# Will this change to a Trainium2 kernel pass its check?

The kernel runs 3 model parts in a row (fnetl, yuan, dsdec) on the 8 cores of one Trainium2 chip. It is written with Tile and Bass and kept as a source tree under src/, which a build step joins into one file. The check builds it, runs it in the instruction-level simulator with the race detector on, and compares the outputs with a reference. The source before the change passes.

## The change

~~~diff
--- a/src/fnetl/stage_norm.py
+++ b/src/fnetl/stage_norm.py
@@ -12,7 +12,7 @@
             fold.start(kit, part, residual[part])
         kit.warm(s, 3, 5)
         full = [fold.receive(kit, s, part, part) for part in range(2)]
-        kit.stream.feed(16, after=(pe, full[1]))
+        kit.stream.feed(8.5, after=(pe, full[1]))
         sums = [a.bank(6, 80), a.bank(7, 80)]
         count, rate = norm.centered(kit, full, [a.bank(0, 320), a.bank(1, 320)], sums, vec(kit, "fnetl_g_b0"))
         act.hold(nc.vector, count)
--- a/src/schedule.py
+++ b/src/schedule.py
@@ -60,16 +60,17 @@
     stage_queries.run(kit)
     send(scatter_tokens(a["QS"][:], a["GQ"][:]))
     stage_cache.turn_sequence(kit, 2)
-    stage_finish.run(kit, 0)
     stage_attend.run(kit)
     send(*(scatter_rows(a["CTX"][32 * b : 32 * b + 16, :], a["GC"][8 * b : 8 * b + 8]) for b in range(3)))
-    stage_finish.run(kit, 1)
+    stage_finish.run(kit, 0)
     stage_out.run(kit)
     y1 = a["Y1G"]
     rows = [to_root(a[f"Y1R{h}"][:40, :], y1[:], lambda r, h=h: y1[:, r, h, :]) for h in range(2)]
-    send(gather(flat(a["OS"]), a["GO"][:]), *rows)
+    send(gather(flat(a["OS"]), a["GO"][:]), rows[0])
+    stage_finish.run(kit, 1)
     dsdec_ffn.run(kit)
-    send(*(to_root(flat(a[f"FS{part}"]), a[f"IN{part}"][:], lambda r, part=part: a[f"IN{part}"][:, r, 0:192]) for part in range(2)))
+    last = [to_root(flat(a[f"FS{part}"]), a[f"IN{part}"][:], lambda r, part=part: a[f"IN{part}"][:, r, 0:192]) for part in range(2)]
+    send(rows[1], *last)
     store(kit, kit.outs[1][:, :].rearrange("(r p) (h f) -> p r h f", r=8, h=2), y1[:])
     dsdec_finish.run(kit)
     for part in range(2):
~~~

## Review

The diff moves stage_finish.run calls and the Y1R1 transfer in src/schedule.py and lowers a stream feed from 16 to 8.5 in src/fnetl/stage_norm.py. What does the whole schedule look like around the hunk, and which stages stand between the old and new places?

~~~text
$ cat -n src/schedule.py | sed -n '1,80p'
1	from concourse import mybir
2	from src.common.exchange import gather, scatter, scatter_rows, scatter_tokens, to_root
3	from src.common.kit import Kit
4	from src.dsdec import config as dsdec_config
5	from src.dsdec import loads as dsdec_loads
6	from src.dsdec import stage_attend, stage_cache, stage_enter, stage_out, stage_queries
7	from src.dsdec import stage_ffn as dsdec_ffn
8	from src.dsdec import stage_finish as dsdec_finish
9	from src.fnetl import config as fnetl_config
10	from src.fnetl import loads as fnetl_loads
11	from src.fnetl import stage_ffn, stage_norm, stage_rows
12	from src.yuan import config as yuan_config
13	from src.yuan import loads as yuan_loads
14	from src.yuan import prepare, stage_attention, stage_finish
15	from src.yuan import stage_ffn as yuan_ffn
16	from src.yuan import stage_norm as yuan_norm
17	def spec():
18	    return {**fnetl_config.SPEC, **yuan_config.SPEC, **dsdec_config.SPEC}
19	def flat(t):
20	    return t[:].rearrange("p m t -> p (m t)")
21	def run(tc, ins, outs):
22	    kit = Kit(tc, ins, outs)
23	    kit.stream.plan(fnetl_loads.plan(kit), yuan_loads.plan(kit), dsdec_loads.plan(kit))
24	    fnetl(kit)
25	    yuan(kit)
26	    dsdec(kit)
27	    assert not kit.stream.pending, kit.stream.pending[0].key
28	def gather_halves(kit, name, *more):
29	    kit.exchange.send(*(gather(flat(kit.arena[f"{name}{part}"]), kit.arena[f"IN{part}"][:]) for part in range(2)), *more)
30	def scatter_parts(kit):
31	    kit.exchange.send(*(scatter(kit.arena[f"OUT{part}"][:], kit.arena[f"IN{part}"][:]) for part in range(2)))
32	def store(kit, out, rows):
33	    for _ in kit.exchange.on_root([mybir.EngineType.SP]):
34	        kit.nc.sync.dma_start(out, rows)
35	def fnetl(kit):
36	    stage_rows.run(kit, kit.nc.scalar.partition_id())
37	    gather_halves(kit, "X1B")
38	    stage_ffn.run(kit)
39	    scatter_parts(kit)
40	    stage_norm.run(kit)
41	def yuan(kit):
42	    a, send = kit.arena, kit.exchange.send
43	    send(gather(flat(a["ZN"]), a["GZ"][:]), to_root(a["Y0R"][:80, :], a["Y0G"][:], lambda r: a["Y0G"][:, r, :]))
44	    prepare.turn_angles(kit, 0)
45	    prepare.zero_short_block(kit)
46	    stage_attention.run(kit)
47	    store(kit, kit.outs[0][:, :].rearrange("(r p) f -> p r f", r=8), a["Y0G"][:])
48	    scatter_parts(kit)
49	    yuan_norm.run(kit)
50	    gather_halves(kit, "H2T", gather(a["LNR"][:, 80:120], a["RATE"][:]))
51	    yuan_ffn.run(kit)
52	    last_rows = [gather(a["P24"][:, part].rearrange("p m t -> p (m t)"), a[f"GX{part}"][:]) for part in range(2)]
53	    rows = [scatter(a[f"OUT{part}"][:], a[f"IN{part}"][:]) for part in range(2)]
54	    send(*last_rows, *rows)
55	def dsdec(kit):
56	    nc, a, send = kit.nc, kit.arena, kit.exchange.send
57	    stage_cache.prepare_weights(kit)
58	    stage_cache.turn_sequence(kit, 1)
59	    stage_enter.run(kit)
60	    stage_queries.run(kit)
61	    send(scatter_tokens(a["QS"][:], a["GQ"][:]))
62	    stage_cache.turn_sequence(kit, 2)
63	    stage_finish.run(kit, 0)
64	    stage_attend.run(kit)
65	    send(*(scatter_rows(a["CTX"][32 * b : 32 * b + 16, :], a["GC"][8 * b : 8 * b + 8]) for b in range(3)))
66	    stage_finish.run(kit, 1)
67	    stage_out.run(kit)
68	    y1 = a["Y1G"]
69	    rows = [to_root(a[f"Y1R{h}"][:40, :], y1[:], lambda r, h=h: y1[:, r, h, :]) for h in range(2)]
70	    send(gather(flat(a["OS"]), a["GO"][:]), *rows)
71	    dsdec_ffn.run(kit)
72	    send(*(to_root(flat(a[f"FS{part}"]), a[f"IN{part}"][:], lambda r, part=part: a[f"IN{part}"][:, r, 0:192]) for part in range(2)))
73	    store(kit, kit.outs[1][:, :].rearrange("(r p) (h f) -> p r h f", r=8, h=2), y1[:])
74	    dsdec_finish.run(kit)
75	    for part in range(2):
76	        cols = slice(1024 * part, 1024 * part + 1024)
77	        nc.sync.dma_start(kit.outs[2][:, cols], a[f"Y2R{part}"][:24, :])
~~~

Lines 55-77 of src/schedule.py showed stage_attend.run, the GC send, stage_out.run and the GO send between the places of stage_finish.run; it is imported from src.yuan at line 14. What does stage_finish.run read, allocate and place for each half?

~~~text
$ cat -n src/yuan/stage_finish.py | sed -n '1,60p'
1	from concourse import mybir
2	from src.common import fold
3	from src.yuan.config import KZ, ROWS
4	ADD = mybir.AluOpType.add
5	def run(kit, part):
6	    nc, a, pe, act, dve = kit.nc, kit.arena, kit.pe, kit.act, kit.dve
7	    with kit.section(f"yuan_finish{part}") as s:
8	        y, rows_out = a[f"Y1T{part}"], a[f"Y1R{part}"]
9	        pe.hold(nc.vector, fold.receive(kit, s, part, part, first=True))
10	        bank = a.bank(part, 320).rearrange("p (m t) -> p m t", m=KZ)
11	        n = dve.tick(nc.vector.tensor_tensor(y[:], bank, a["X2"][:, KZ * part : KZ * part + KZ, :], ADD))
12	        dve.hold(nc.tensor, n)
13	        rows = a.bank(2 + part, 1024, rows=ROWS, dtype=mybir.dt.bfloat16)
14	        for j in range(KZ):
15	            ins = nc.tensor.transpose(rows[:, 128 * j : 128 * j + 128], y[:, j, :], a["CB"][:, :128])
16	        pe.hold(nc.scalar, pe.tick(ins))
17	        act.tick(nc.scalar.copy(rows_out[:ROWS, :], rows))
18	        s.ends(act, rows_out)
19	        s.last()
20	        s.ends(pe, y, a["CB"])
21	        s.ends(dve, y, a["X2"])
22	        s.ends_all(pe, act, dve)
~~~

Lines 8-22 of src/yuan/stage_finish.py use Y1T, Y1R, X2, CB, bank part, bank 2 + part and fold.receive(kit, s, part, part, first=True). Where are Y1T, Y1R, X2, IN0, OS, GO, FS, Y1G and related tiles placed in memory, and who else touches them?

~~~text
$ grep -rnE 'Y1[TRG]|"X2"|"CB"|\bIN[01{]|"OS"|"GO"|FS[0-9{]|\.bank\(|stream\.feed\(' src
src/schedule.py:29:    kit.exchange.send(*(gather(flat(kit.arena[f"{name}{part}"]), kit.arena[f"IN{part}"][:]) for part in range(2)), *more)
src/schedule.py:31:    kit.exchange.send(*(scatter(kit.arena[f"OUT{part}"][:], kit.arena[f"IN{part}"][:]) for part in range(2)))
src/schedule.py:53:    rows = [scatter(a[f"OUT{part}"][:], a[f"IN{part}"][:]) for part in range(2)]
src/schedule.py:68:    y1 = a["Y1G"]
src/schedule.py:69:    rows = [to_root(a[f"Y1R{h}"][:40, :], y1[:], lambda r, h=h: y1[:, r, h, :]) for h in range(2)]
src/schedule.py:70:    send(gather(flat(a["OS"]), a["GO"][:]), *rows)
src/schedule.py:72:    send(*(to_root(flat(a[f"FS{part}"]), a[f"IN{part}"][:], lambda r, part=part: a[f"IN{part}"][:, r, 0:192]) for part in range(2)))
src/common/evacuate.py:11:            outs.append(a.bank(banks[m % len(banks)], 8 * tokens))
src/common/kit.py:23:            ins = nc.tensor.matmul(self.arena.bank(bank, 256), zero[:, :128], zero[:], start=True, stop=True)
src/common/constants.py:46:    identity = dve.tick(nc.vector.tensor_copy(a["CB"][:, :128], a["IDF"][:]))
src/common/constants.py:54:    turned = a.bank(bank, ROWS, dtype=mybir.dt.bfloat16)
src/common/constants.py:55:    pe.hold(nc.vector, pe.tick(nc.tensor.transpose(turned, a["VECR"][:ROWS, :], a["CB"][:ROWS, :ROWS])))
src/common/constants.py:60:    kit.dve.tick(kit.nc.vector.tensor_copy(kit.arena["CB"][:, 128:640], kit.arena["TABF"][:]))
src/common/plan.py:24:    "CB": ("K", 0, (128, 640), bf),
src/common/plan.py:66:    "IN0": ("IN", 0, (128, 8, 320), bf),
src/common/plan.py:67:    "IN1": ("IN", 5120, (128, 8, 320), bf),
src/common/plan.py:84:    "X2": ("W1", 0, (128, 16, 40), f32),
src/common/plan.py:92:    "Y1T0": ("W8", 0, (128, 8, 40), bf),
src/common/plan.py:93:    "Y1T1": ("W8", 640, (128, 8, 40), bf),
src/common/plan.py:94:    "Y1G": ("B", 0, (40, 8, 2, 1024), bf),
src/common/plan.py:95:    "Y1R0": ("W11", 0, (128, 1024), bf),
src/common/plan.py:96:    "Y1R1": ("W11", 2048, (128, 1024), bf),
src/common/plan.py:114:    "GO": ("OUT", 0, (128, 8, 384), bf),
src/common/plan.py:122:    "OS": ("W7", 0, (128, 16, 24), bf),
src/common/plan.py:126:    "FS0": ("W9", 576, (128, 8, 24), bf),
src/common/plan.py:127:    "FS1": ("W9", 960, (128, 8, 24), bf),
src/common/fold.py:5:    identity = kit.arena["CB"][:, :128] if residual.dtype == mybir.dt.bfloat16 else kit.arena["IDF"][:]
src/common/fold.py:6:    kit.nc.tensor.matmul(kit.arena.bank(bank, 320), identity, residual, start=True, stop=False)
src/common/fold.py:8:    nc, a, got = kit.nc, kit.arena, kit.arena[f"IN{part}"]
src/common/fold.py:10:        ins = nc.tensor.matmul(a.bank(bank, 320), a["CB"][:, :128], got[:, r, :], start=first and r == 0, stop=r == 7)
src/fnetl/stage_rows.py:14:        kit.stream.feed(until="WD1")
src/fnetl/stage_rows.py:18:        banks = [a.bank(b, 320) for b in dft.V_BANKS]
src/fnetl/stage_rows.py:20:        count, rate = norm.centered(kit, full, banks, [a.bank(6, 80), a.bank(7, 80)], vec(kit, "fnetl_g_a0"))
src/fnetl/stage_rows.py:28:        s.ends(pe, *a.get("CB", "CT", "CTT", "X", "XO", "CD", "SD", "PT", "VECR", "VB", "SQ", "ONES_B"))
src/fnetl/stage_rows.py:30:        s.ends(dve, *a.get("IDF", "CB", "VECB", "YGA", "ONES_B", "EPS", "ZERO", "CTT", "PT", "VB", "VS", "CV", "LNR"))
src/fnetl/stage_ffn.py:20:    column, out, sums = vec(kit, "fnetl_b_a0"), a["STAT"][:, KD : KD + KF], a.bank(BIAS_BANK, KF)
src/fnetl/stage_ffn.py:31:        got = a[f"IN{part}"][:].rearrange("p r (k t) -> p r k t", k=4)
src/fnetl/stage_ffn.py:36:                        a.bank(2 * m + h, HALF), a["WU1"][:, 4 * part + k, cols(m)], got[:, 4 * h : 4 * h + 4, k, :],
src/fnetl/stage_ffn.py:44:                    ins = nc.scalar.activation(a["H1"][:, m, HALF * h : HALF * h + HALF], a.bank(2 * m + h, HALF), GELU, bias=bias[:, m : m + 1])
src/fnetl/stage_ffn.py:60:                    a.bank(bank, HALF), a["WD1"][:, k, cols(m)], a["H1"][:, k, HALF * h : HALF * h + HALF],
(154 lines in all)
~~~

That grep placed X2 at W1 0, Y1T1 at W8 640, Y1R1 at W11 2048, OS at W7, FS0 and FS1 at W9, and IN0 and IN1 in IN (src/common/plan.py lines 66-127). What shares the same regions and byte ranges?

~~~text
$ cat -n src/common/plan.py | sed -n '1,80p'
1	from concourse import mybir
2	bf, f32 = mybir.dt.bfloat16, mybir.dt.float32
3	REGIONS = {
4	    "K": 7552,
5	    "A": 44032,
6	    "B": 32768,
7	    "C": 24576,
8	    "D": 16384,
9	    "F": 27648,
10	    "H": 12288,
11	    "OUT": 10240,
12	    "IN": 10240,
13	    "W1": 2560,
14	    "W2": 6144,
15	    "W6": 4864,
16	    "W7": 1280,
17	    "W8": 1280,
18	    "W9": 1664,
19	    "W11": 4096,
20	    "W12": 768,
21	    "W13": 2304,
22	}
23	PLACES = {
24	    "CB": ("K", 0, (128, 640), bf),
25	    "ONES_B": ("K", 1280, (128, 128), bf),
26	    "IDF": ("K", 1536, (128, 128), f32),
27	    "VECB": ("K", 2048, (128, 108), bf),
28	    "YGA": ("K", 2272, (128, 16), f32),
29	    "EPS": ("K", 2336, (128, 1), f32),
30	    "TURN3": ("K", 2368, (128, 2), bf),
31	    "COS2": ("K", 2400, (128, 320), bf),
32	    "SIN2": ("K", 3040, (128, 320), bf),
33	    "M3": ("K", 3680, (128, 128), bf),
34	    "STAT": ("K", 4064, (128, 64), f32),
35	    "LNR": ("K", 4320, (128, 160), f32),
36	    "GCR": ("K", 4960, (3, 512), bf),
37	    "QP": ("K", 5984, (128, 5, 3, 32), bf),
38	    "MASK": ("K", 7488, (128, 1), f32),
39	    "ZERO": ("K", 6976, (128, 256), bf),
40	    "X": ("A", 0, (128, 5, 1024), bf),
41	    "CD": ("A", 10240, (128, 8, 1024), bf),
42	    "SD": ("A", 26624, (128, 8, 1024), bf),
43	    "CT": ("C", 0, (128, 2, 640), bf),
44	    "X1R": ("C", 0, (128, 8, 80), f32),
45	    "CTT": ("C", 2560, (128, 5, 160), bf),
46	    "PT": ("C", 4160, (128, 8, 2, 80), bf),
47	    "XO": ("C", 6720, (128, 1024), bf),
48	    "TABF": ("C", 8768, (128, 512), f32),
49	    "VECR": ("C", 10816, (128, 128), bf),
50	    "CSN": ("C", 11584, (128, 2, 3, 128), bf),
51	    "Y0R": ("C", 13120, (128, 1024), bf),
52	    "H1": ("C", 15360, (128, 4, 640), bf),
53	    "WU1": ("D", 0, (128, 8, 512), bf),
54	    "WD1": ("D", 8192, (128, 4, 1024), bf),
55	    "FOLD": ("H", 0, (128, 4, 256), bf),
56	    "VS": ("W1", 0, (128, 8, 80), f32),
57	    "CV": ("W2", 0, (128, 8, 80), f32),
58	    "SQ": ("W2", 2560, (128, 8, 80), bf),
59	    "X1B0": ("W2", 3840, (128, 4, 80), bf),
60	    "X1B1": ("W2", 4480, (128, 4, 80), bf),
61	    "VB": ("W7", 0, (128, 8, 80), bf),
62	    "Y0T": ("W8", 0, (128, 8, 80), bf),
63	    "Y0G": ("F", 0, (80, 8, 1024), bf),
64	    "OUT0": ("OUT", 0, (128, 8, 320), bf),
65	    "OUT1": ("OUT", 5120, (128, 8, 320), bf),
66	    "IN0": ("IN", 0, (128, 8, 320), bf),
67	    "IN1": ("IN", 5120, (128, 8, 320), bf),
68	    "WG": ("A", 0, (128, 16, 688), bf),
69	    "WU": ("A", 22016, (128, 16, 688), bf),
70	    "WQ": ("B", 0, (128, 16, 256), bf),
71	    "WK": ("B", 8192, (128, 16, 256), bf),
72	    "WV": ("B", 16384, (128, 16, 256), bf),
73	    "WO": ("B", 24576, (128, 2, 2048), bf),
74	    "WDN": ("C", 0, (128, 6, 2048), bf),
75	    "ZN": ("W12", 0, (128, 8, 40), bf),
76	    "GZ": ("IN", 0, (128, 8, 320), bf),
77	    "GZC": ("IN", 5120, (128, 8, 320), bf),
78	    "PTT": ("D", 0, (128, 2, 3, 320), bf),
79	    "V": ("D", 3840, (128, 3, 256), bf),
80	    "P": ("D", 5376, (128, 2, 3, 320), bf),
~~~

The same grep result placed X2 at line 84 of src/common/plan.py, and Y1T0, Y1T1, Y1R0 and Y1R1 in lines 92-96. Which tiles of dsdec overlap X2, Y1T0, Y1T1, Y1R0, Y1R1, IN0 or IN1 there?

~~~text
$ cat -n src/common/plan.py | sed -n '81,160p'
81	    "QK": ("D", 9216, (128, 4, 320), bf),
82	    "AB": ("D", 11776, (128, 2, 2, 320), bf),
83	    "MIX": ("D", 14336, (128, 2, 320), bf),
84	    "X2": ("W1", 0, (128, 16, 40), f32),
85	    "GT": ("W2", 0, (128, 2, 2, 320), bf),
86	    "RATE": ("W7", 0, (128, 8, 40), f32),
87	    "SQ2": ("W2", 2560, (128, 16, 40), bf),
88	    "H2T0": ("W2", 3840, (128, 8, 40), bf),
89	    "H2T1": ("W2", 4480, (128, 8, 40), bf),
90	    "HID": ("W6", 0, (128, 6, 320), bf),
91	    "SG": ("W9", 0, (128, 2, 320), bf),
92	    "Y1T0": ("W8", 0, (128, 8, 40), bf),
93	    "Y1T1": ("W8", 640, (128, 8, 40), bf),
94	    "Y1G": ("B", 0, (40, 8, 2, 1024), bf),
95	    "Y1R0": ("W11", 0, (128, 1024), bf),
96	    "Y1R1": ("W11", 2048, (128, 1024), bf),
97	    "XM": ("W11", 0, (128, 16, 24), bf),
98	    "P24": ("W7", 0, (128, 2, 8, 24), bf),
99	    "WG3": ("A", 0, (128, 16, 684), bf),
100	    "WU3": ("A", 21888, (128, 16, 684), bf),
101	    "LATT": ("B", 0, (128, 4, 3, 1024), bf),
102	    "ROTT": ("B", 24576, (128, 3, 1024), bf),
103	    "WQ3": ("D", 0, (128, 16, 384), bf),
104	    "WKV": ("D", 12288, (128, 16, 72), bf),
105	    "LAT": ("F", 0, (128, 3, 8, 512), bf),
106	    "ROT": ("F", 24576, (128, 3, 8, 64), bf),
107	    "WUK": ("H", 0, (128, 4, 256), bf),
108	    "WUV": ("H", 2048, (128, 4, 256), bf),
109	    "WUKT": ("B", 30720, (128, 2, 512), bf),
110	    "WO3": ("H", 4096, (128, 2, 2048), bf),
111	    "GX0": ("W2", 0, (128, 8, 192), bf),
112	    "GX1": ("W2", 3072, (128, 8, 192), bf),
113	    "X3T": ("W12", 0, (128, 16, 24), bf),
114	    "GO": ("OUT", 0, (128, 8, 384), bf),
115	    "X4": ("W1", 0, (128, 16, 24), f32),
116	    "DR": ("W2", 0, (128, 576), f32),
117	    "SQ3": ("W2", 2560, (128, 16, 24), bf),
118	    "H3T": ("W2", 3840, (128, 16, 24), bf),
119	    "PR": ("W6", 0, (128, 1040), bf),
120	    "PRT": ("W6", 2080, (128, 9, 96), bf),
121	    "CTX": ("W6", 3808, (128, 512), bf),
122	    "OS": ("W7", 0, (128, 16, 24), bf),
123	    "Y2T": ("W8", 0, (128, 16, 24), bf),
124	    "SG3": ("W9", 0, (128, 6, 24), bf),
125	    "GT3": ("W2", 0, (128, 2, 6, 24), f32),
126	    "FS0": ("W9", 576, (128, 8, 24), bf),
127	    "FS1": ("W9", 960, (128, 8, 24), bf),
128	    "HID3": ("W9", 1344, (128, 6, 24), bf),
129	    "Y2R0": ("W11", 0, (128, 1024), bf),
130	    "Y2R1": ("W11", 2048, (128, 1024), bf),
131	    "QS": ("OUT", 0, (24, 1224), bf),
132	    "GQ": ("OUT", 2464, (24, 1224), bf),
133	    "KT": ("W13", 0, (128, 3), bf),
134	    "GC": ("OUT", 6144, (24, 2, 512), bf),
135	    "GCT": ("W13", 1152, (128, 2, 4, 24), bf),
136	    "QB": ("W13", 1920, (128, 4, 24), bf),
137	    "MX3": ("W13", 2112, (128, 2, 24), bf),
138	    "LNT": ("W13", 2208, (128, 5, 3), bf),
139	    "PD": ("W13", 2240, (128, 3), bf),
140	    "LNB": ("D", 14592, (128, 512), bf),
141	}
~~~

In src/common/plan.py X4 (W1, 16 x 24 x 4 = 1536 bytes from 0) overlaps the second half of X2 (bytes 1280 to 2560), which line 11 of stage_finish.py reads. Hazards: X4 over X2, Y2T over Y1T1, IN reuse, banks 1 and 3, receipt counts, stream feed. Does stage_out write X4, and which banks does it take?

~~~text
$ cat -n src/dsdec/stage_out.py | sed -n '1,60p'
1	from concourse import mybir
2	from src.common.layout import cols
3	from src.dsdec.config import B, KC, KD
4	def run(kit):
5	    nc, a, pe, act, dve = kit.nc, kit.arena, kit.pe, kit.act, kit.dve
6	    with kit.section("dsdec_out") as s:
7	        turned = a.bank(2, 2 * KC * B, dtype=mybir.dt.bfloat16).rearrange("p (h k t) -> p h k t", h=2, k=KC)
8	        for head in range(2):
9	            for k in range(KC):
10	                ins = nc.tensor.transpose(turned[:, head, k, :], a["GC"][:, head, cols(k)], a["CB"][:B, :B])
11	        pe.hold(nc.vector, pe.tick(ins))
12	        dve.hold(nc.tensor, dve.tick(nc.vector.tensor_copy(a["GCT"][:], turned)))
13	        mixed = a.bank(0, 2 * B).rearrange("p (h t) -> p h t", h=2)
14	        for head in range(2):
15	            for k in range(KC):
16	                latents = a["GCT"][:, head, k, :].rearrange("p (b r) -> p r b", b=3)
17	                w = a["WUV"][:, k, 128 * head : 128 * head + 128]
18	                ins = nc.tensor.matmul(mixed[:, head, :], w, latents, start=k == 0, stop=k == KC - 1)
19	        pe.hold(nc.vector, pe.tick(ins))
20	        dve.hold(nc.tensor, dve.tick(nc.vector.tensor_copy(a["MX3"][:], mixed)))
21	        out = a.bank(1, KD * B).rearrange("p (m t) -> p m t", m=KD)
22	        for m in range(KD):
23	            for head in range(2):
24	                ins = nc.tensor.matmul(out[:, m, :], a["WO3"][:, head, cols(m)], a["MX3"][:, head, :], start=head == 0, stop=head == 1)
25	        pe.hold(nc.scalar, pe.tick(ins))
26	        act.tick(nc.scalar.copy(a["OS"][:], out))
27	        s.ends(act, a["OS"])
28	        s.last()
29	        s.ends(pe, *a.get("CB", "GC", "GCT", "WUV", "WO3", "MX3"))
30	        s.ends(dve, *a.get("GCT", "MX3"))
31	        s.ends_all(pe, act, dve)
~~~

Lines 7-26 of stage_out.py write GCT, MX3 and OS, not X4, so X4 stays open; they use banks 0, 1 and 2, with ACT reading bank 1 at line 26. How does src/common/exchange.py, imported at schedule.py line 2, count receipts, and which semaphores does each send use?

~~~text
$ cat -n src/common/exchange.py | sed -n '1,80p'
1	from typing import NamedTuple
2	from concourse import mybir
3	from concourse.libnrt import PhysicalAddress, get_dma_mask_from_physical, logical_to_physical_core_id
4	CORES = [list(range(8))]
5	ARMS = 128
6	class Part(NamedTuple):
7	    src: object
8	    dst: object
9	    form: dict
10	    slot: object = None
11	def gather(src, dst):
12	    return Part(src, dst, dict(repeat="R p f -> S p R f"))
13	def scatter(src, dst):
14	    return Part(src, dst, dict(rearrange="R p S f -> S p R f"))
15	def scatter_tokens(src, dst):
16	    return Part(src, dst, dict(rearrange="R (S b) c -> S (b R) c"))
17	def scatter_rows(src, dst):
18	    return Part(src, dst, dict(rearrange="R (S h) c -> S R h c"))
19	def to_root(src, dst, slot):
20	    return Part(src, dst, {}, slot)
21	class Exchange:
22	    def __init__(self, tc):
23	        self.tc = tc
24	    def send(self, *parts):
25	        outs = [part.dst for part in parts]
26	        with self.tc.collective(replica_groups=CORES, shared_outs=outs, sems=len(outs)) as cc:
27	            waits = []
28	            for part, arrived in zip(parts, cc.sems):
29	                if part.slot:
30	                    self._to_root(cc, arrived, part)
31	                else:
32	                    waits.append((part, arrived, cc.remote_dma_broadcast_einops(part.dst, part.src, remote_sem=arrived, **part.form)))
33	            for part, arrived, step in waits:
34	                cc.wait_inc(arrived, step, acquire=[part.dst])
35	        self.tc.no_sync_barrier()
36	    def _to_root(self, cc, arrived, part):
37	        for arm in self.tc.SwitchCoreId([mybir.EngineType.Pool], n=ARMS):
38	            rank, root = place_of(arm)
39	            engines = get_dma_mask_from_physical(int(arm), root.phys)
40	            cc.remote_dma(part.slot(rank), part.src, remote_sem=arrived, pid=root.pnc, routing_id=root.rid, dma_engine_mask=engines)
41	            if rank == 0:
42	                cc.wait_inc(arrived, sum(masks_to_root(arm)), acquire=[part.dst])
43	    def on_root(self, engines):
44	        for arm in self.tc.SwitchCoreId(engines, n=ARMS):
45	            if place_of(arm)[0] == 0:
46	                yield arm
47	def place_of(arm):
48	    rank = arm.logical % 8
49	    return rank, PhysicalAddress.from_phys(logical_to_physical_core_id(arm.logical - rank, arm.node_id_4))
50	def masks_to_root(arm):
51	    cores = [logical_to_physical_core_id(arm.logical + r, arm.node_id_4) for r in range(8)]
52	    return [get_dma_mask_from_physical(core, int(arm)).bit_count() for core in cores]
~~~

Lines 24-35 of exchange.py give each part of a send a semaphore of that collective, with tiles acquired through wait_inc and a barrier at line 35; receipt counts are not shared there. The other hunk lowers kit.stream.feed(16) to 8.5. How does the stream pick, order and guard its loads in src/common/stream.py?

~~~text
$ cat -n src/common/stream.py | sed -n '1,70p'
1	from collections import namedtuple
2	RING = 12
3	Load = namedtuple("Load", "key target dst src")
4	Ticket = namedtuple("Ticket", "section sem value")
5	def kilobytes(load):
6	    return load.dst.free_nbytes() / 1024
7	class Stream:
8	    def __init__(self, tc):
9	        self.nc = tc.nc
10	        self.sems = [tc.alloc_semaphore(f"stream_{i}") for i in range(RING)]
11	        self.counts = [0] * RING
12	        self.turn = 0
13	        self.section = None
14	        self.pending, self.tickets = [], {}
15	        self.side, self.side_count = tc.alloc_semaphore("stream_side"), 0
16	    def enter(self, section):
17	        self.section, self.counts, self.side_count = section, [0] * RING, 0
18	    def plan(self, *lists):
19	        for loads in lists:
20	            self.pending += loads
21	    def feed(self, size=None, *, until=None, after=None):
22	        if after:
23	            after[0].hold(self.nc.sync, after[1])
24	        if until:
25	            size = sum(map(kilobytes, self.pending[: 1 + max(i for i, x in enumerate(self.pending) if x.key == until)]))
26	        while self.pending and size >= kilobytes(self.pending[0]) - 0.01:
27	            load = self.pending.pop(0)
28	            size -= kilobytes(load)
29	            self.start(load)
30	    def aside(self, engine, loads):
31	        for load in loads:
32	            engine.dma_start(load.dst, load.src).then_inc(self.side, 16)
33	        self.side_count += 16 * len(loads)
34	        for load in loads:
35	            self.section.at(self.side, self.side_count, (load.target,))
36	            self.tickets[load.key] = [Ticket(self.section, self.side, self.side_count)]
37	    def start(self, load):
38	        engine = self.nc.sync
39	        i = self.turn % RING
40	        self.turn += 1
41	        if self.counts[i]:
42	            engine.wait_ge(self.sems[i], self.counts[i])
43	        engine.dma_start(load.dst, load.src).then_inc(self.sems[i], 16)
44	        self.counts[i] += 16
45	        self.section.at(self.sems[i], self.counts[i], (load.target,))
46	        self.tickets.setdefault(load.key, []).append(Ticket(self.section, self.sems[i], self.counts[i]))
47	    def hold(self, engine, *keys):
48	        for ticket in (t for key in keys for t in self.tickets[key]):
49	            if ticket.section is self.section:
50	                engine.wait_ge(ticket.sem, ticket.value)
~~~

Lines 21-50 of stream.py showed that feed pops loads in order while they fit the kilobyte size, and hold raises a KeyError for a key not yet started and waits on a ticket of the current section alone. Which loads does yuan_loads.plan, called at schedule.py line 23, list in order, with what sizes?

~~~text
$ cat -n src/yuan/loads.py | sed -n '1,50p'
1	from src.common import layout
2	from src.common.stream import Load
3	from src.yuan.config import HID
4	def angles(kit):
5	    out, csn = [], kit.arena["CSN"]
6	    for c, name in enumerate(("yuan_cos", "yuan_sin")):
7	        src = kit.ins[name]
8	        for half in (slice(0, 64), slice(64, 128)):
9	            out.append(Load("CSN", csn, csn[:120, c, 0:2, half], src[0:240, :].rearrange("(i p) e -> p i e", i=2)))
10	            out.append(Load("CSN", csn, csn[:80, c, 2, half], src[240:320, :]))
11	    return out
12	def plan(kit):
13	    out = []
14	    for place, name in (("WK", "yuan_w_k"), ("WQ", "yuan_w_q"), ("WV", "yuan_w_v")):
15	        out += layout.load(kit, place, name)
16	    out += angles(kit)
17	    wo, src = kit.arena["WO"], kit.ins["yuan_w_o"]
18	    out += [Load("WO", wo, wo[:, h, :], src[128 * h : 128 * h + 128, :]) for h in range(2)]
19	    gate, up = layout.load(kit, "WG", "yuan_w_gate", 4), layout.load(kit, "WU", "yuan_w_up", 4)
20	    for pair in zip(gate, up):
21	        out += pair
22	    wd, src = kit.arena["WDN"], kit.ins["yuan_w_down"]
23	    out += [Load("WDN", wd, wd[:, k, :], src[128 * k : 128 * k + 128, :]) for k in range(5)]
24	    return out + [Load("WDN", wd, wd[at : at + HID - 640, 5, :], src[640:HID, :]) for at in (0, 64)]
~~~

Lines 13-24 of loads.py list WK, WQ, WV, CSN (1.5 kilobytes in all by its slices), WO (two of 4), then WG and WU pairs and WDN. Which feed, aside and stream.hold calls exist in fnetl, yuan and dsdec, in what sizes, and which keys do they wait on?

~~~text
$ grep -rnE 'stream\.(feed|hold|aside|enter)|def (hold|load|section|ends_all|last)\b|"X4"|"Y2T"' src
src/common/section.py:10:        self.kit.stream.enter(self)
src/common/section.py:15:    def ends_all(self, *lines):
src/common/section.py:20:    def last(self):
src/common/kit.py:18:    def section(self, name):
src/common/lines.py:10:    def hold(self, engine, count=None):
src/common/stream.py:47:    def hold(self, engine, *keys):
src/common/constants.py:42:    kit.stream.aside(engine, loads + extra)
src/common/constants.py:44:    nc, dve, a, hold = kit.nc, kit.dve, kit.arena, kit.stream.hold
src/common/constants.py:53:    kit.stream.hold(nc.tensor, "VECR")
src/common/plan.py:115:    "X4": ("W1", 0, (128, 16, 24), f32),
src/common/plan.py:123:    "Y2T": ("W8", 0, (128, 16, 24), bf),
src/common/layout.py:4:def load(kit, place, name, pieces=1):
src/build.py:158:def load(name):
src/fnetl/stage_rows.py:14:        kit.stream.feed(until="WD1")
src/fnetl/stage_ffn.py:83:        kit.stream.feed(until="WV", after=(pe, 3))
src/fnetl/dft.py:7:    nc, a, pe, act, dve, hold = kit.nc, kit.arena, kit.pe, kit.act, kit.dve, kit.stream.hold
src/fnetl/stage_norm.py:15:        kit.stream.feed(16, after=(pe, full[1]))
src/dsdec/stage_enter.py:17:        kit.stream.feed(32.5, after=(pe, pe.n))
src/dsdec/stage_ffn.py:33:                dve.tick(nc.vector.tensor_copy(a["X4"][:], x4))
src/dsdec/stage_ffn.py:64:        s.ends(dve, *a.get("X4", "H3T", "LNR", "VECB", "SG3", "GT3", "HID3"))
src/dsdec/stage_finish.py:13:            n = dve.tick(nc.vector.tensor_tensor(a["Y2T"][:, m, :], total.rearrange("p (m t) -> p m t", m=KD // 2), a["X4"][:, m, :], ADD))
src/dsdec/stage_finish.py:17:                ins = nc.tensor.transpose(rows[:, 128 * j : 128 * j + 128], a["Y2T"][:, 8 * part + j, :], a["CB"][:, :128])
src/dsdec/stage_finish.py:22:        s.ends(pe, *a.get("IN0", "IN1", "CB", "Y2T"))
src/dsdec/stage_finish.py:23:        s.ends(dve, *a.get("X4", "Y2T"))
src/dsdec/stage_attend.py:99:        kit.stream.feed(until="WD3", after=(pe, pe.n))
src/yuan/stage_ffn.py:30:                kit.stream.feed(until="WO3", after=(pe, pe.tick(ins)))
src/yuan/stage_ffn.py:51:        kit.stream.feed(10.8, after=(pe, full))
src/yuan/stage_ffn.py:74:        kit.stream.hold(nc.tensor, "WDN")
src/yuan/stage_attention.py:10:        kit.stream.feed(until="WU", after=(pe, 2))
src/yuan/prepare.py:17:                kit.stream.hold(nc.scalar, place)
~~~

The list puts X4's write at dsdec/stage_ffn.py:33, after stage_out in both orders, and Y2T's at stage_finish.py:13 of dsdec. After feed until WV, 16 reached CSN, both WO and one WG piece at most; 8.5 takes CSN 1.5 and one WO of 4, leaving 3. Does src/yuan/stage_attention.py wait for the second WO load?

~~~text
$ cat -n src/yuan/stage_attention.py | sed -n '1,80p'
1	from src.common import evacuate
2	from src.common.layout import cols
3	from src.yuan import attend
4	from src.yuan.config import KD, ROWS
5	def run(kit):
6	    nc, a, pe, act, dve = kit.nc, kit.arena, kit.pe, kit.act, kit.dve
7	    with kit.section("yuan_attention") as s:
8	        kit.warm(s, 7, 5)
9	        mixed = attend.run(kit, s)
10	        kit.stream.feed(until="WU", after=(pe, 2))
11	        act.hold(nc.tensor, mixed)
12	        def product(blocks, outs):
13	            ends = []
14	            for m, out in zip(blocks, outs):
15	                for h in range(2):
16	                    ins = nc.tensor.matmul(out, a["WO"][:, h, cols(m)], a["MIX"][:, h, :], start=h == 0, stop=h == 1)
17	                ends.append(ins)
18	            return ends
19	        evacuate.by_receiver(kit, s, KD, (4, 7, 0, 1, 5, 6), product, per_part=8, tokens=ROWS)
20	        s.last()
21	        s.ends(kit.pool, *a.get("GZ", "GZC"))
22	        s.ends(pe, *a.get("AB", "QK", "V", "P", "PTT", "MIX", "WO", "CB"))
23	        s.ends(act, *a.get("QK", "V", "P", "PTT", "MIX", "STAT"))
24	        s.ends(dve, *a.get("AB", "COS2", "SIN2", "V", "P", "PTT", "STAT"))
25	        s.ends_all(pe, act, dve)
~~~

Line 11 of stage_attention.py holds nc.tensor for mixed before the WO matmul at line 16, and the full grep list has no stream.hold naming WO; line 10 feeds the second WO in this section. Does src/common/section.py, listed by that grep, add a wait between tile accesses inside one section?

~~~text
$ cat -n src/common/section.py | sed -n '1,60p'
1	class Section:
2	    def __init__(self, kit, name):
3	        self.kit, self.done = kit, {}
4	        self.guard = kit.tc.tile_critical(name=name, done=self.done)
5	    def __enter__(self):
6	        for line in self.kit.lines:
7	            line.n = 0
8	        self.kit.arena.touched.clear()
9	        self.kit.arena.used.clear()
10	        self.kit.stream.enter(self)
11	        self.guard.__enter__()
12	        return self
13	    def ends(self, line, *tensors):
14	        self.at(line.sem, line.n, tensors)
15	    def ends_all(self, *lines):
16	        for line in lines:
17	            self.ends(line, *(self.kit.arena.banks[i] for i in sorted(self.kit.arena.touched)))
18	    def at(self, sem, value, tensors):
19	        self.done.setdefault((sem, value), []).extend(t[:] for t in tensors)
20	    def last(self):
21	        for line in self.kit.lines:
22	            if line.n:
23	                line.chain()
24	                line.tick(line.engine.nop())
25	                self.at(line.sem, line.n, ())
26	    def __exit__(self, *exc):
27	        listed = {t.name for tensors in self.done.values() for t in tensors}
28	        missing = {name for name in self.kit.arena.used if self.kit.arena.placed[name].name not in listed}
29	        assert exc[0] or not missing, f"done= leaves out {sorted(missing)}: the section would drain"
30	        for line in self.kit.lines:
31	            assert exc[0] or not line.n or (line.sem, line.n) in self.done, "last() is missing"
32	        return self.guard.__exit__(*exc)
~~~

Section.py shows the answer: lines 13-25 collect end counts for done, and nothing there inserts a wait between WO's load and its matmul inside the section. Among the open points are bank 1 and IN1 in the moved finish, and Tile's own view of WO. Does the check report the unguarded second WO load?

## Verdict

1. The change lowers stage_norm.py:15 from 16 to 8.5 kilobytes, moves both stage_finish runs later and puts Y1R1's transfer in the last send. 2. After fnetl/stage_ffn.py:83 has fed through WV, loads.py:16-21 leaves CSN (1.5), WO (two of 4), then WG and WU. The old 16 covered 1.5 + 8 = 9.5, so both WO halves were started at stage_norm.py:15, ahead of attention's section. The new 8.5 covers 1.5 + 4 = 5.5; the 3 left is below 4, so WO half 1 stays pending. 3. stage_attention.py:10 then starts it on nc.sync, in the section whose matmul at line 16 reads WO[:, h]. Line 11 holds nc.tensor for mixed alone; the grep of stream.hold names no WO, and section.py:13-19 adds end counts, not waits. DMA write and PE read are unordered: this should fire. Landing first in time is likely, so a race rather than an unwritten read. 4. X4 over X2: written at dsdec/stage_ffn.py:33, still after finish 1; closed. Y2T over Y1T1: written in dsdec/stage_finish.py:13, later than both; closed. 5. Receipts: exchange.py:26-34 gives each part of a send its own semaphore of that collective. 6. Bank 1 is now rewritten by finish 1 after stage_out.py:26; Tile likely orders it through ends_all, not read in Tile itself, so open, weighed low. IN1 before the last send is likely ordered the same way; also open.

Forecast: data race.

## The check

~~~text
tile_stack_fnetl_yuan_dsdec.py: 41 modules, 1822 lines
E   concourse.bass_interp.WorkerRaceCondition: Worker process crashed during simulation: 1 (exit code 1), 2 (exit code 1), 3 (exit code 1), 4 (exit code 1), 5 (exit code 1), 6 (exit code 1), 7 (exit code 1), 8 (exit code 1)
E   Worker 1 raised bass_rust.RaceCondition: Single-core race (core 0)
E   READ(timed_kernel/WO_106) without proper synchronization with prior op WRITE(timed_kernel/WO_106) that updates stream_7 to 48, but this READ only waited on stream_7 >= 32. The prior op is SDMA packets on HWDGE queue of SP (qSPDynamicHW) engines 0,1,2,3,4,5,6,7,8,9,10,11,12,13,14,15 (#32 on engine 0).
E   Prior Instruction I-1559 :  SP DMACopy wait:S[stream_6]>=48 out=[dt.bfloat16@timed_kernel/WO_106_set+2048:[[4096, 128], [1, 2048]]] in=[dt.bfloat16@yuan_w_o_set+262144:[[2048, 128], [1, 2048]]] queue=qSPDynamicHW mode=Copy oob_is_err=True cce_op=AluOpType.bypass single_packet=False ant_dge_precooked=True  update:S[stream_7]+=16 layer=timed_kernel
E   Current Instruction I-1570 :  PE Matmult out=[dt.float32@bank4_set:[[512, 128], [1, 320]]] in=[dt.bfloat16@timed_kernel/MIX_1546_set+320:[[640, 128], [1, 320]], dt.bfloat16@timed_kernel/WO_106_set+2048:[[4096, 128], [1, 128]]] start_tensor_calc=False stop_tensor_calc=True tile_size=(128, 128) tile_position=(0, 0)  update:S[line_pe]++1 layer=timed_kernel
E   Prior WRITE AP: PhysicalAccessPattern(ap=[[4096, 128], [1, 2048]], offset=2048, dtype=dt.bfloat16, dynamic_ap_info=None, memref='timed_kernel/WO_106', memsetref='timed_kernel/WO_106_set', shape_register=None, bass_ap=None)
E   Current READ AP: PhysicalAccessPattern(ap=[[4096, 128], [1, 128]], offset=2048, dtype=dt.bfloat16, dynamic_ap_info=None, memref='timed_kernel/WO_106', memsetref='timed_kernel/WO_106_set', shape_register=None, bass_ap=None)
E   Shadow view of prior WRITE:716
E   Shadow view of current READ:833
E   Prior Instruction Traceback:
E     File "test_sim_stack_fnetl_yuan_dsdec.py", line 1161, in test_tile_stack_fnetl_yuan_dsdec
E       _rtest()
E     File "test_sim_stack_fnetl_yuan_dsdec.py", line 867, in test_tile_stack_fnetl_yuan_dsdec
E       _ret = tile_stack_fnetl_yuan_dsdec_kernel(tc, ins, outs)
E     File "src/main.py:5, in tile_stack_fnetl_yuan_dsdec_kernel
E       schedule__run(tc, ins, outs)
E     File "src/schedule.py:25, in schedule__run
E       schedule__yuan(kit)
E     File "src/schedule.py:46, in schedule__yuan
E       yuan_stage_attention__run(kit)
E     File "src/yuan/stage_attention.py:10, in yuan_stage_attention__run
E       kit.stream.feed(until="WU", after=(pe, 2))
E     File "src/common/stream.py:29, in feed
E       self.start(load)
E     File "src/common/stream.py:43, in start
E       engine.dma_start(load.dst, load.src).then_inc(self.sems[i], 16)
E   Current Instruction Traceback:
E     File "test_sim_stack_fnetl_yuan_dsdec.py", line 1161, in test_tile_stack_fnetl_yuan_dsdec
E       _rtest()
E     File "test_sim_stack_fnetl_yuan_dsdec.py", line 867, in test_tile_stack_fnetl_yuan_dsdec
E       _ret = tile_stack_fnetl_yuan_dsdec_kernel(tc, ins, outs)
E     File "src/main.py:5, in tile_stack_fnetl_yuan_dsdec_kernel
E       schedule__run(tc, ins, outs)
E     File "src/schedule.py:25, in schedule__run
E       schedule__yuan(kit)
E     File "src/schedule.py:46, in schedule__yuan
E       yuan_stage_attention__run(kit)
E     File "src/yuan/stage_attention.py:19, in yuan_stage_attention__run
E       common_evacuate__by_receiver(kit, s, yuan_config__KD, (4, 7, 0, 1, 5, 6), product, per_part=8, tokens=yuan_config__ROWS)
E     File "src/common/evacuate.py:12, in common_evacuate__by_receiver
...
E     File "src/yuan/stage_attention.py:16, in product
E       ins = nc.tensor.matmul(out, a["WO"][:, h, common_layout__cols(m)], a["MIX"][:, h, :], start=h == 0, stop=h == 1)
E   caused by RuntimeError: in instruction I-1570: OpDebugInfo(OpDebugInfoData { op_name: None, tensorizer_id: None, filename: Some("tile_stack_fnetl_yuan_dsdec.py"), lineno: Some(1581), bass_funcname: Some("yuan_stage_attention__run.<locals>.product"), kernel_name: Some("test_tile_stack_fnetl_yuan_dsdec:timed_kernel"), 
E   (The other workers' errors are in this exception's `raised`, and on stderr.)
1 failed
~~~

## Finding the cause

The output names WO_106: SP's load started at stage_attention.py:10 brings stream_7 to 48, and the PE matmul at line 16 waited for 32 only. The earlier grep listed a stream.hold at src/yuan/prepare.py:17. How does that file hold an engine for a load?

~~~text
$ cat -n src/yuan/prepare.py | sed -n '1,50p'
1	from concourse import mybir
2	from src.common import constants
3	from src.common.constants import vec
4	from src.common.layout import zero_tail
5	from src.yuan.config import KZ
6	ALU = mybir.AluOpType
7	RING = 4
8	class FoldHalves:
9	    def __init__(self, kit, places):
10	        self.kit, self.todo, self.added = kit, [(place, k) for place in places for k in range(KZ)], []
11	    def steps(self, count):
12	        kit, nc = self.kit, self.kit.nc
13	        for _ in range(min(count, len(self.todo))):
14	            (place, k), n = self.todo.pop(0), len(self.added)
15	            w, high = kit.arena[place], kit.arena["FOLD"][:, n % RING, :]
16	            if k == 0:
17	                kit.stream.hold(nc.scalar, place)
18	            if n >= RING:
19	                kit.dve.hold(nc.scalar, self.added[n - RING])
20	            scale = kit.arena["YGA"][:, k + KZ : k + KZ + 1]
21	            kit.act.hold(nc.vector, kit.act.tick(nc.scalar.mul(high, w[:, k + KZ, :], scale)))
22	            gain = vec(kit, "yuan_g_a")[:, k : k + 1]
23	            self.added.append(kit.dve.tick(nc.vector.scalar_tensor_tensor(w[:, k, :], w[:, k, :], gain, high, ALU.mult, ALU.add)))
24	def zero_short_block(kit):
25	    with kit.section("yuan_zero") as s:
26	        kit.pool.tick(zero_tail(kit.nc.gpsimd, kit.arena["WDN"]))
27	        s.last()
28	        s.ends(kit.pool, kit.arena["WDN"])
29	def turn_angles(kit, bank):
30	    nc, a, pe, dve = kit.nc, kit.arena, kit.pe, kit.dve
31	    with kit.section("yuan_angles") as s:
32	        turned = a.bank(bank, 640, dtype=mybir.dt.bfloat16)
33	        for c in range(2):
34	            for i, rows in enumerate((120, 120, 80)):
35	                at = 320 * c + 120 * i
36	                ins = nc.tensor.transpose(turned[:, at : at + rows], a["CSN"][:rows, c, i, :], a["CB"][:rows, :rows])
37	        constants.cast_tables_rest(kit)
38	        pe.hold(nc.vector, pe.tick(ins))
39	        nc.vector.tensor_copy(a["COS2"][:], turned[:, 0:320])
40	        dve.tick(nc.vector.tensor_copy(a["SIN2"][:], turned[:, 320:640]))
41	        s.last()
42	        s.ends(pe, *a.get("CSN", "CB"))
43	        s.ends(dve, *a.get("COS2", "SIN2", "CB", "TABF"))
44	        s.ends_all(pe, dve)
~~~

The grep also listed a stream.hold on nc.tensor for WDN at src/yuan/stage_ffn.py:74, with a feed at line 51 of that file. Does a hold on nc.tensor there stand before the matmuls that read loads fed in the same section?

~~~text
$ cat -n src/yuan/stage_ffn.py | sed -n '40,90p'
40	            dve.tick(nc.vector.tensor_tensor(scaled[:, 1, :], up, rate, MULT))
41	            dve.hold(nc.scalar, over)
42	            act.hold(nc.vector, act.tick(nc.scalar.activation(gated, scaled[:, 0, :], SILU)))
43	            dve.chain()
44	            if m == len(FT) - 1:
45	                pool.hold(nc.vector)
46	                nc.vector.tensor_tensor(a["HID"][64 : 64 + count, m, :], gated, scaled[:, 1, :], MULT)
47	            made.append(dve.tick(nc.vector.tensor_tensor(a["HID"][:count, m, :], gated, scaled[:, 1, :], MULT)))
48	        s.ends(act, a["GT"])
49	        s.ends(dve, *a.get("GT", "RATE"))
50	        s.ends(pe, *a.get("IN0", "IN1", "WG", "WU"))
51	        kit.stream.feed(10.8, after=(pe, full))
52	        nc.scalar.preload_act_table_set(norm.TABLES)
53	        def product(blocks, outs):
54	            for m, out in zip(blocks, outs):
55	                for k in range(len(FT) - 1):
56	                    if m == 0:
57	                        dve.hold(nc.tensor, made[k])
58	                    nc.tensor.matmul(out, a["WDN"][:, k, cols(m)], a["HID"][:, k, :], start=k == 0, stop=False)
59	            if blocks[0] == 0:
60	                dve.hold(nc.tensor, made[-1])
61	            for half, m, out in zip((slice(0, 64), slice(64, 128)), blocks, outs):
62	                nc.tensor.matmul(out, a["WDN"][half, len(FT) - 1, cols(m)], a["HID"][half, len(FT) - 1, :], start=False, stop=False)
63	            return [
64	                nc.tensor.matmul(out[:, T - 24 :], a["CB"][:, :128], a["XM"][:, m, :], start=False, stop=True)
65	                for m, out in zip(blocks, outs)
66	            ]
67	        def last_rows(part):
68	            act.hold(nc.vector)
69	            dve.chain()
70	            late = a[f"OUT{part}"][:, 7, :].rearrange("p (m t) -> p m t", m=8)[:, :, LATE:]
71	            dve.tick(nc.vector.tensor_copy(a["P24"][:, part], late))
72	            s.ends(dve, a["P24"])
73	        dve.hold(nc.tensor, made[2])
74	        kit.stream.hold(nc.tensor, "WDN")
75	        evacuate.by_receiver(kit, s, KD, (4, 5, 6, 7, 0, 1, 2, 3), product, per_part=8, tokens=ROWS, after_part=last_rows)
76	        s.last()
77	        s.ends(pool, a["HID"])
78	        s.ends(pe, *a.get("HID", "WDN", "XM", "CB"))
79	        s.ends(act, a["SG"])
80	        s.ends(dve, *a.get("SG", "HID"))
81	        s.ends_all(pe, act, dve)
~~~

Line 74 of yuan/stage_ffn.py answers yes: nc.tensor is held for WDN ahead of the product calls, after the feed at line 51. stage_attention.py has no such line for WO. With the 8.5 feed and the moved finish kept, does the same hold before the WO matmuls clear the race, and does anything else appear?

The race detector names WO_106: the matmul at stage_attention.py:16 reads WO half 1 (offset 2048) without a wait for SP's DMA, which raises stream_7 to 48; PE had waited for 32. With feed(8.5) at fnetl/stage_norm.py:15, CSN (1.5) and WO half 0 (4) fit and half 1 does not, since 3 kilobytes remain. Half 1 is therefore started by feed(until="WU") at stage_attention.py:10, inside the section that reads it. Line 11 holds nc.tensor for mixed alone, and Section.at adds only an end entry for done. Under feed(16) both halves were started at stage_norm.py:15, ahead of attention's section, so attention needed no wait of its own. The changed line that set it off is the feed size.

~~~diff
--- a/src/yuan/stage_attention.py
+++ b/src/yuan/stage_attention.py
@@ -9,6 +9,7 @@
         mixed = attend.run(kit, s)
         kit.stream.feed(until="WU", after=(pe, 2))
         act.hold(nc.tensor, mixed)
+        kit.stream.hold(nc.tensor, "WO")
         def product(blocks, outs):
             ends = []
             for m, out in zip(blocks, outs):
~~~

PE will wait for the ticket of WO half 1 in the attention section, so the race on WO_106 should disappear. The SP load waits for an early PE count, so no cycle is expected. The check will likely pass; the moved stage_finish runs are the remaining risk.

~~~text
tile_stack_fnetl_yuan_dsdec.py: 41 modules, 1823 lines
Relative error of output 0 in the simulator: 2.731e-03
Relative error of output 1 in the simulator: 6.372e-03
Relative error of output 2 in the simulator: 7.368e-03
1 passed
~~~

## Why

With feed(8.5) at src/fnetl/stage_norm.py:15, CSN (1.5 kilobytes) and the first WO half (4) fit; the second half does not. It is started by feed(until="WU") at src/yuan/stage_attention.py:10, in the section whose matmul at line 16 reads WO. Line 11 holds PE for mixed, not for that load. The changed kernel failed with a RaceCondition: SP's DMA to WO_106 raises stream_7 to 48, while the PE read had waited for 32. Adding only kit.stream.hold(nc.tensor, "WO") after line 11, with the smaller feed and the moved stage_finish runs kept, passed.

In these runs, WO's matmuls held without a stream.hold while both halves were fed in an earlier section, failed once the second half was fed in the reading section, and held again with a stream.hold there.

Read before the verdict: src/schedule.py:1-80, src/yuan/stage_finish.py:1-60, src/common/plan.py:1-80, src/common/plan.py:81-160, src/dsdec/stage_out.py:1-60, src/common/exchange.py:1-80, src/common/stream.py:1-70, src/yuan/loads.py:1-50, src/yuan/stage_attention.py:1-80, src/common/section.py:1-60.
